# Will this change to a Trainium2 kernel pass its check?

The kernel runs 3 model parts in a row (fnetl, yuan, dsdec) on the 8 cores of one Trainium2 chip. It is written with Tile and Bass and kept as a source tree under src/, which a build step joins into one file. The check builds it, runs it in the instruction-level simulator with the race detector on, and compares the outputs with a reference. The source before the change passes.

## The change

~~~diff
--- a/src/common/exchange.py
+++ b/src/common/exchange.py
@@ -29,30 +29,35 @@
             yield
             assert not self.sems, f"{len(self.sems)} sends are missing"
             self.opened = None
-    def send(self, *parts):
+    def send(self, *parts, also=()):
         if not self.opened:
             with self.over(*(part.dst for part in parts)):
-                self._send(parts)
+                self._send(parts, also)
         else:
-            self._send(parts)
+            self._send(parts, also)
         self.tc.no_sync_barrier()
-    def _send(self, parts):
-        cc, waits = self.opened, []
-        for part in parts:
-            arrived = self.sems.pop(0)
-            if part.slot:
-                self._to_root(cc, arrived, part)
-            else:
-                waits.append((part, arrived, cc.remote_dma_broadcast_einops(part.dst, part.src, remote_sem=arrived, **part.form)))
-        for part, arrived, step in waits:
-            cc.wait_inc(arrived, step, acquire=[part.dst])
-    def _to_root(self, cc, arrived, part):
+    def _send(self, parts, also):
+        cc, parts = self.opened, [(part, self.sems.pop(0)) for part in parts]
+        rooted = [(part, arrived) for part, arrived in parts if part.slot]
+        steps = [
+            (part, arrived, cc.remote_dma_broadcast_einops(part.dst, part.src, remote_sem=arrived, **part.form))
+            for part, arrived in parts
+            if not part.slot
+        ]
+        for part, arrived, step in steps:
+            cc.wait_inc(arrived, step, acquire=[part.dst, *also], block_collective=bool(rooted))
+            also = ()
+        if rooted:
+            self._to_root(cc, rooted)
+    def _to_root(self, cc, parts):
         for arm in self.tc.SwitchCoreId([mybir.EngineType.Pool], n=ARMS):
             rank, root = place_of(arm)
             engines = get_dma_mask_from_physical(int(arm), root.phys)
-            cc.remote_dma(part.slot(rank), part.src, remote_sem=arrived, pid=root.pnc, routing_id=root.rid, dma_engine_mask=engines)
+            for part, arrived in parts:
+                cc.remote_dma(part.slot(rank), part.src, remote_sem=arrived, pid=root.pnc, routing_id=root.rid, dma_engine_mask=engines)
             if rank == 0:
-                cc.wait_inc(arrived, sum(masks_to_root(arm)), acquire=[part.dst])
+                for part, arrived in parts:
+                    cc.wait_inc(arrived, sum(masks_to_root(arm)), acquire=[part.dst])
     def on_root(self, engines):
         for arm in self.tc.SwitchCoreId(engines, n=ARMS):
             if place_of(arm)[0] == 0:
--- a/src/common/plan.py
+++ b/src/common/plan.py
@@ -93,7 +93,8 @@
     "SG": ("W9", 0, (128, 2, 320), bf),
     "Y1T0": ("W8", 0, (128, 8, 40), bf),
     "Y1T1": ("W8", 640, (128, 8, 40), bf),
-    "Y1G": ("B", 0, (40, 8, 2, 1024), bf),
+    "Y1G0": ("D", 0, (40, 8, 1024), bf),
+    "Y1G1": ("B", 0, (40, 8, 1024), bf),
     "Y1R0": ("W11", 0, (128, 1024), bf),
     "Y1R1": ("W11", 2048, (128, 1024), bf),
     "XM": ("W11", 0, (128, 16, 24), bf),
@@ -139,6 +140,6 @@
     "MX3": ("W13", 2112, (128, 2, 24), bf),
     "LNT": ("W13", 2208, (128, 5, 3), bf),
     "PD": ("W13", 2240, (128, 3), bf),
-    "LNB": ("D", 14592, (128, 512), bf),
+    "LNB": ("W1", 1536, (3, 512), bf),
 }
 
--- a/src/dsdec/stage_ffn.py
+++ b/src/dsdec/stage_ffn.py
@@ -31,7 +31,6 @@
                 nc.scalar.preload_act_table(ACTF.Silu)
                 act.hold(nc.vector, known)
                 dve.tick(nc.vector.tensor_copy(a["X4"][:], x4))
-                pe.hold(nc.sync)
             if m % 3 == 2:
                 full.append(pe.tick(ins))
         dve.chain()
--- a/src/schedule.py
+++ b/src/schedule.py
@@ -25,11 +25,13 @@
     yuan(kit)
     dsdec(kit)
     assert not kit.stream.pending, kit.stream.pending[0].key
-def gather_halves(kit, name, *more):
-    kit.exchange.send(*(gather(flat(kit.arena[f"{name}{part}"]), kit.arena[f"IN{part}"][:]) for part in range(2)), *more)
+def gather_halves(kit, name, *more, also=()):
+    halves = (gather(flat(kit.arena[f"{name}{part}"]), kit.arena[f"IN{part}"][:]) for part in range(2))
+    kit.exchange.send(*halves, *more, also=also)
 def scatter_parts(kit):
     kit.exchange.send(*(scatter(kit.arena[f"OUT{part}"][:], kit.arena[f"SUM{part}"][:]) for part in range(2)))
 def store(kit, out, rows):
+    out = out.rearrange("(r p) f -> p r f", r=8)
     for _ in kit.exchange.on_root([mybir.EngineType.SP]):
         kit.nc.sync.dma_start(out, rows)
 def fnetl(kit):
@@ -44,11 +46,11 @@
     prepare.turn_angles(kit, (0, 1))
     prepare.zero_short_block(kit)
     stage_attention.run(kit)
-    store(kit, kit.outs[0][:, :].rearrange("(r p) f -> p r f", r=8), a["Y0G"][:])
     with kit.exchange.over(*a.get("SUM0", "SUM1", "IN0", "IN1", "RATE")):
         scatter_parts(kit)
         yuan_norm.run(kit)
-        gather_halves(kit, "H2T", gather(a["LNR"][:, 80:120], a["RATE"][:]))
+        gather_halves(kit, "H2T", gather(a["LNR"][:, 80:120], a["RATE"][:]), also=[a["Y0G"][:]])
+    store(kit, kit.outs[0][:, :], a["Y0G"][:])
     yuan_ffn.run(kit)
     last_rows = [gather(a["P24"][:, part].rearrange("p m t -> p (m t)"), a[f"GX{part}"][:]) for part in range(2)]
     rows = [scatter(a[f"OUT{part}"][:], a[f"IN{part}"][:]) for part in range(2)]
@@ -62,16 +64,19 @@
     stage_queries.run(kit)
     send(scatter_tokens(a["QS"][:], a["GQ"][:]))
     stage_finish.run(kit, 0)
-    stage_attend.run(kit)
-    send(*(scatter_rows(a["CTX"][32 * b : 32 * b + 16, :], a["GC"][8 * b : 8 * b + 8]) for b in range(3)))
+    rows = [to_root(a[f"Y1R{h}"][:40, :], a[f"Y1G{h}"][:], lambda r, h=h: a[f"Y1G{h}"][:, r, :]) for h in range(2)]
+    contexts = [scatter_rows(a["CTX"][32 * b : 32 * b + 16, :], a["GC"][8 * b : 8 * b + 8]) for b in range(3)]
+    with kit.exchange.over(a["Y1G0"], *(part.dst for part in contexts)):
+        send(rows[0])
+        stage_attend.run(kit)
+        store(kit, kit.outs[1][:, :1024], a["Y1G0"][:])
+        send(*contexts)
     stage_finish.run(kit, 1)
     stage_out.run(kit)
-    y1 = a["Y1G"]
-    rows = [to_root(a[f"Y1R{h}"][:40, :], y1[:], lambda r, h=h: y1[:, r, h, :]) for h in range(2)]
-    send(gather(flat(a["OS"]), a["GO"][:]), *rows)
+    send(gather(flat(a["OS"]), a["GO"][:]), rows[1])
+    store(kit, kit.outs[1][:, 1024:], a["Y1G1"][:])
     dsdec_ffn.run(kit)
     send(*(to_root(flat(a[f"FS{part}"]), a[f"IN{part}"][:], lambda r, part=part: a[f"IN{part}"][:, r, 0:192]) for part in range(2)))
-    store(kit, kit.outs[1][:, :].rearrange("(r p) (h f) -> p r h f", r=8, h=2), y1[:])
     dsdec_finish.run(kit)
     for part in range(2):
         cols = slice(1024 * part, 1024 * part + 1024)
~~~

## Review

The change reorders sends and stores, splits Y1G into Y1G0 and Y1G1 and moves LNB in the plan, and drops a hold in stage_ffn. The question here is which offsets and shapes the plan entries have, and in which hosts Y1G and LNB are placed before the change.

~~~text
$ cat -n src/common/plan.py | sed -n '80,146p'
80	    "PTT": ("D", 0, (128, 2, 3, 320), bf),
81	    "V": ("D", 3840, (128, 3, 256), bf),
82	    "P": ("D", 5376, (128, 2, 3, 320), bf),
83	    "QK": ("D", 9216, (128, 4, 320), bf),
84	    "AB": ("D", 11776, (128, 2, 2, 320), bf),
85	    "MIX": ("D", 14336, (128, 2, 320), bf),
86	    "X2": ("W1", 0, (128, 16, 40), f32),
87	    "GT": ("W2", 0, (128, 2, 2, 320), bf),
88	    "RATE": ("W7", 0, (128, 8, 40), f32),
89	    "SQ2": ("W2", 2560, (128, 16, 40), bf),
90	    "H2T0": ("W2", 3840, (128, 8, 40), bf),
91	    "H2T1": ("W2", 4480, (128, 8, 40), bf),
92	    "HID": ("W6", 0, (128, 6, 320), bf),
93	    "SG": ("W9", 0, (128, 2, 320), bf),
94	    "Y1T0": ("W8", 0, (128, 8, 40), bf),
95	    "Y1T1": ("W8", 640, (128, 8, 40), bf),
96	    "Y1G": ("B", 0, (40, 8, 2, 1024), bf),
97	    "Y1R0": ("W11", 0, (128, 1024), bf),
98	    "Y1R1": ("W11", 2048, (128, 1024), bf),
99	    "XM": ("W11", 0, (128, 16, 24), bf),
100	    "P24": ("W7", 0, (128, 2, 8, 24), bf),
101	    "WG3": ("A", 0, (128, 16, 684), bf),
102	    "WU3": ("A", 21888, (128, 16, 684), bf),
103	    "LATT": ("B", 0, (128, 4, 3, 1024), bf),
104	    "ROTT": ("B", 24576, (128, 3, 1024), bf),
105	    "WQ3": ("D", 0, (128, 16, 384), bf),
106	    "WKV": ("D", 12288, (128, 16, 72), bf),
107	    "LAT": ("F", 0, (128, 3, 8, 512), bf),
108	    "ROT": ("F", 24576, (128, 3, 8, 64), bf),
109	    "WUK": ("H", 0, (128, 4, 256), bf),
110	    "WUV": ("H", 2048, (128, 4, 256), bf),
111	    "WUKT": ("B", 30720, (128, 2, 512), bf),
112	    "WO3": ("H", 4096, (128, 2, 2048), bf),
113	    "GX0": ("W2", 0, (128, 8, 192), bf),
114	    "GX1": ("W2", 3072, (128, 8, 192), bf),
115	    "X3T": ("W12", 0, (128, 16, 24), bf),
116	    "GO": ("OUT", 0, (128, 8, 384), bf),
117	    "X4": ("W1", 0, (128, 16, 24), f32),
118	    "DR": ("W2", 0, (128, 576), f32),
119	    "SQ3": ("W2", 2560, (128, 16, 24), bf),
120	    "H3T": ("W2", 3840, (128, 16, 24), bf),
121	    "PR": ("W6", 0, (128, 1040), bf),
122	    "PRT": ("W6", 2080, (128, 9, 96), bf),
123	    "CTX": ("W6", 3808, (128, 512), bf),
124	    "OS": ("W7", 0, (128, 16, 24), bf),
125	    "Y2T": ("W8", 0, (128, 16, 24), bf),
126	    "SG3": ("W9", 0, (128, 6, 24), bf),
127	    "GT3": ("W2", 0, (128, 2, 6, 24), f32),
128	    "FS0": ("W9", 576, (128, 8, 24), bf),
129	    "FS1": ("W9", 960, (128, 8, 24), bf),
130	    "HID3": ("W9", 1344, (128, 6, 24), bf),
131	    "Y2R0": ("W11", 0, (128, 1024), bf),
132	    "Y2R1": ("W11", 2048, (128, 1024), bf),
133	    "QS": ("OUT", 0, (24, 1224), bf),
134	    "GQ": ("OUT", 2464, (24, 1224), bf),
135	    "KT": ("W13", 0, (128, 3), bf),
136	    "GC": ("OUT", 6144, (24, 2, 512), bf),
137	    "GCT": ("W13", 1152, (128, 2, 4, 24), bf),
138	    "QB": ("W13", 1920, (128, 4, 24), bf),
139	    "MX3": ("W13", 2112, (128, 2, 24), bf),
140	    "LNT": ("W13", 2208, (128, 5, 3), bf),
141	    "PD": ("W13", 2240, (128, 3), bf),
142	    "LNB": ("D", 14592, (128, 512), bf),
143	}
~~~

The plan shows offsets are bytes: the new Y1G0 takes D 0 to 16384, over WQ3 and WKV, and LNB at W1 1536 abuts X4, which ends at 16*24*4 = 1536. The question: in what order does src/schedule.py run the stages and sends?

~~~text
$ cat -n src/schedule.py | sed -n '1,80p'
1	from concourse import mybir
2	from src.common.exchange import gather, scatter, scatter_rows, scatter_tokens, to_root
3	from src.common.kit import Kit
4	from src.dsdec import config as dsdec_config
5	from src.dsdec import loads as dsdec_loads
6	from src.dsdec import stage_attend, stage_cache, stage_enter, stage_out, stage_queries
7	from src.dsdec import stage_ffn as dsdec_ffn
8	from src.dsdec import stage_finish as dsdec_finish
9	from src.fnetl import config as fnetl_config
10	from src.fnetl import loads as fnetl_loads
11	from src.fnetl import stage_ffn, stage_norm, stage_rows
12	from src.yuan import config as yuan_config
13	from src.yuan import loads as yuan_loads
14	from src.yuan import prepare, stage_attention, stage_finish
15	from src.yuan import stage_ffn as yuan_ffn
16	from src.yuan import stage_norm as yuan_norm
17	def spec():
18	    return {**fnetl_config.SPEC, **yuan_config.SPEC, **dsdec_config.SPEC}
19	def flat(t):
20	    return t[:].rearrange("p m t -> p (m t)")
21	def run(tc, ins, outs):
22	    kit = Kit(tc, ins, outs)
23	    kit.stream.plan(fnetl_loads.plan(kit), yuan_loads.plan(kit), dsdec_loads.plan(kit))
24	    fnetl(kit)
25	    yuan(kit)
26	    dsdec(kit)
27	    assert not kit.stream.pending, kit.stream.pending[0].key
28	def gather_halves(kit, name, *more):
29	    kit.exchange.send(*(gather(flat(kit.arena[f"{name}{part}"]), kit.arena[f"IN{part}"][:]) for part in range(2)), *more)
30	def scatter_parts(kit):
31	    kit.exchange.send(*(scatter(kit.arena[f"OUT{part}"][:], kit.arena[f"SUM{part}"][:]) for part in range(2)))
32	def store(kit, out, rows):
33	    for _ in kit.exchange.on_root([mybir.EngineType.SP]):
34	        kit.nc.sync.dma_start(out, rows)
35	def fnetl(kit):
36	    stage_rows.run(kit, kit.nc.scalar.partition_id())
37	    gather_halves(kit, "X1B")
38	    stage_ffn.run(kit)
39	    scatter_parts(kit)
40	    stage_norm.run(kit)
41	def yuan(kit):
42	    a, send = kit.arena, kit.exchange.send
43	    send(gather(flat(a["ZN"]), a["GZ"][:]), to_root(a["Y0R"][:80, :], a["Y0G"][:], lambda r: a["Y0G"][:, r, :]))
44	    prepare.turn_angles(kit, (0, 1))
45	    prepare.zero_short_block(kit)
46	    stage_attention.run(kit)
47	    store(kit, kit.outs[0][:, :].rearrange("(r p) f -> p r f", r=8), a["Y0G"][:])
48	    with kit.exchange.over(*a.get("SUM0", "SUM1", "IN0", "IN1", "RATE")):
49	        scatter_parts(kit)
50	        yuan_norm.run(kit)
51	        gather_halves(kit, "H2T", gather(a["LNR"][:, 80:120], a["RATE"][:]))
52	    yuan_ffn.run(kit)
53	    last_rows = [gather(a["P24"][:, part].rearrange("p m t -> p (m t)"), a[f"GX{part}"][:]) for part in range(2)]
54	    rows = [scatter(a[f"OUT{part}"][:], a[f"IN{part}"][:]) for part in range(2)]
55	    send(*last_rows, *rows)
56	def dsdec(kit):
57	    nc, a, send = kit.nc, kit.arena, kit.exchange.send
58	    stage_cache.prepare_weights(kit)
59	    stage_cache.turn_sequence(kit, 1)
60	    stage_cache.turn_sequence(kit, 2)
61	    stage_enter.run(kit)
62	    stage_queries.run(kit)
63	    send(scatter_tokens(a["QS"][:], a["GQ"][:]))
64	    stage_finish.run(kit, 0)
65	    stage_attend.run(kit)
66	    send(*(scatter_rows(a["CTX"][32 * b : 32 * b + 16, :], a["GC"][8 * b : 8 * b + 8]) for b in range(3)))
67	    stage_finish.run(kit, 1)
68	    stage_out.run(kit)
69	    y1 = a["Y1G"]
70	    rows = [to_root(a[f"Y1R{h}"][:40, :], y1[:], lambda r, h=h: y1[:, r, h, :]) for h in range(2)]
71	    send(gather(flat(a["OS"]), a["GO"][:]), *rows)
72	    dsdec_ffn.run(kit)
73	    send(*(to_root(flat(a[f"FS{part}"]), a[f"IN{part}"][:], lambda r, part=part: a[f"IN{part}"][:, r, 0:192]) for part in range(2)))
74	    store(kit, kit.outs[1][:, :].rearrange("(r p) (h f) -> p r h f", r=8, h=2), y1[:])
75	    dsdec_finish.run(kit)
76	    for part in range(2):
77	        cols = slice(1024 * part, 1024 * part + 1024)
78	        nc.sync.dma_start(kit.outs[2][:, cols], a[f"Y2R{part}"][:24, :])
~~~

The plan puts LNB in D before the change, after WKV, and the change moves it to W1 where X2 and X4 lie. The question here is which lines of src/ name LNB, X2, X4, LNR, WQ3, WKV, Y1G or Y1R.

~~~text
$ grep -rnE 'LNB|"X2"|"X4"|LNR|WQ3|WKV|Y1G|Y1R|"LNT"' src
src/schedule.py:51:        gather_halves(kit, "H2T", gather(a["LNR"][:, 80:120], a["RATE"][:]))
src/schedule.py:69:    y1 = a["Y1G"]
src/schedule.py:70:    rows = [to_root(a[f"Y1R{h}"][:40, :], y1[:], lambda r, h=h: y1[:, r, h, :]) for h in range(2)]
src/common/norm.py:14:    nc, act, lnr = kit.nc, kit.act, kit.arena["LNR"]
src/common/plan.py:35:    "LNR": ("K", 4320, (128, 160), f32),
src/common/plan.py:86:    "X2": ("W1", 0, (128, 16, 40), f32),
src/common/plan.py:96:    "Y1G": ("B", 0, (40, 8, 2, 1024), bf),
src/common/plan.py:97:    "Y1R0": ("W11", 0, (128, 1024), bf),
src/common/plan.py:98:    "Y1R1": ("W11", 2048, (128, 1024), bf),
src/common/plan.py:105:    "WQ3": ("D", 0, (128, 16, 384), bf),
src/common/plan.py:106:    "WKV": ("D", 12288, (128, 16, 72), bf),
src/common/plan.py:117:    "X4": ("W1", 0, (128, 16, 24), f32),
src/common/plan.py:140:    "LNT": ("W13", 2208, (128, 5, 3), bf),
src/common/plan.py:142:    "LNB": ("D", 14592, (128, 512), bf),
src/fnetl/stage_rows.py:29:        s.ends(act, *a.get("PT", "VB", "VS", "CV", "SQ", "LNR", "EPS"))
src/fnetl/stage_rows.py:30:        s.ends(dve, *a.get("IDF", "CB", "VECB", "YGA", "ONES_B", "EPS", "ZERO", "CTT", "PT", "VB", "VS", "CV", "LNR"))
src/fnetl/stage_ffn.py:14:    rate = norm.over(a["LNR"][:, 80 : 80 + ROWS], KD)
src/fnetl/stage_ffn.py:92:        s.ends(pool, *a.get("CV", "STAT", "LNR"))
src/fnetl/stage_norm.py:39:        s.ends(act, *a.get("VB", "VS", "CV", "SQ", "LNR", "Y0T", "EPS", "SQ2"))
src/fnetl/stage_norm.py:40:        s.ends(dve, *a.get("VB", "VS", "CV", "LNR", "Y0T", "VECB"))
src/dsdec/stage_ffn.py:33:                dve.tick(nc.vector.tensor_copy(a["X4"][:], x4))
src/dsdec/stage_ffn.py:63:        s.ends(act, *a.get("SQ3", "LNR", "EPS", "SG3", "GT3"))
src/dsdec/stage_ffn.py:64:        s.ends(dve, *a.get("X4", "H3T", "LNR", "VECB", "SG3", "GT3", "HID3"))
src/dsdec/stage_finish.py:13:            n = dve.tick(nc.vector.tensor_tensor(a["Y2T"][:, m, :], total.rearrange("p (m t) -> p m t", m=KD // 2), a["X4"][:, m, :], ADD))
src/dsdec/stage_finish.py:23:        s.ends(dve, *a.get("X4", "Y2T"))
src/dsdec/stage_attend.py:39:            ins = nc.tensor.matmul(out, a["QP"][:rows, k, b, :], a["LNT"][:rows, k, b : b + 1], start=k == 0, stop=k == KC)
src/dsdec/stage_attend.py:90:                p, lat = prt[:MINE, t, 32 * b : 32 * b + 32], a["LNB"][:MINE, :]
src/dsdec/stage_attend.py:113:        s.ends(pe, *a.get("QP", "LATT", "ROTT", "GQ", "CB", "LNB", "M3", "KT", "LNT", "PR", "PD", "PRT", "LAT"))
src/dsdec/stage_attend.py:115:        s.ends(dve, *a.get("QP", "KT", "LNB", "GCR", "LNT", "STAT", "PR", "PD", "PRT", "CB"))
src/dsdec/loads.py:21:    out += layout.load(kit, "WQ3", "dsdec_w_q") + layout.load(kit, "WKV", "dsdec_w_kv")
src/dsdec/stage_queries.py:15:                w = a["WQ3"][:, k, first : first + count]
src/dsdec/stage_queries.py:26:            ins = nc.tensor.matmul(down, h[:, k, :], a["WKV"][:, k, :], start=k == 0, stop=k == KD - 1)
src/dsdec/stage_queries.py:47:        s.ends(pe, *a.get("SQ3", "ONES_B", "H3T", "WQ3", "WKV", "WUKT", "QB", "M3"))
src/dsdec/stage_queries.py:48:        s.ends(act, *a.get("X3T", "SQ3", "LNR", "EPS", "STAT"))
src/dsdec/stage_queries.py:49:        s.ends(dve, *a.get("X3T", "H3T", "LNR", "VECB", "QB"))
src/dsdec/new_token.py:24:        ins = nc.vector.scalar_tensor_tensor(a["LNB"][:MINE, at], piece, rate, a["GCR"][:, at], ALU.mult, ALU.mult)
src/dsdec/new_token.py:37:        nc.tensor.transpose(out[:, 4 * k : 4 * k + 3], a["LNB"][:MINE, cols(k)], a["CB"][:MINE, :MINE])
src/dsdec/new_token.py:41:    nc.vector.tensor_copy(a["LNT"][:, 0:KC, :], out.rearrange("p (k b) -> p k b", b=4)[:, :, 0:3])
src/dsdec/new_token.py:42:    return dve.tick(nc.vector.tensor_copy(a["LNT"][:64, KC, :], key))
src/yuan/stage_finish.py:8:        y, rows_out = a[f"Y1T{part}"], a[f"Y1R{part}"]
(46 lines in all)
~~~

The plan gives offsets in regions but not how regions become tiles or who guards them. The question here is where src/ defines the arena, the holds, the ticks and the chain.

~~~text
$ grep -rnE 'def |class ' src/common
src/common/evacuate.py:2:def by_receiver(kit, s, blocks, banks, product, *, per_part, tokens, after_part=None):
src/common/norm.py:4:def over(ap, blocks):
src/common/norm.py:6:def along(ap, tokens):
src/common/norm.py:8:def column_sum(kit, total, src, *, first=True, last=True):
src/common/norm.py:13:def inverse_rms(kit, total, tokens, width, rows=128):
src/common/norm.py:19:def centered(kit, full, banks, sums, gain, width=1024, tokens=80):
src/common/section.py:1:class Section:
src/common/section.py:2:    def __init__(self, kit, name):
src/common/section.py:5:    def __enter__(self):
src/common/section.py:13:    def ends(self, line, *tensors):
src/common/section.py:15:    def ends_all(self, *lines):
src/common/section.py:18:    def at(self, sem, value, tensors):
src/common/section.py:20:    def last(self):
src/common/section.py:26:    def __exit__(self, *exc):
src/common/kit.py:6:class Kit:
src/common/kit.py:7:    def __init__(self, tc, ins, outs):
src/common/kit.py:18:    def section(self, name):
src/common/kit.py:20:    def warm(self, s, bank, microseconds):
src/common/arena.py:5:class Arena:
src/common/arena.py:6:    def __init__(self, nc):
src/common/arena.py:18:    def __getitem__(self, name):
src/common/arena.py:28:    def get(self, *names):
src/common/arena.py:30:    def bank(self, i, cols, *, rows=128, at=0, dtype=mybir.dt.float32):
src/common/lines.py:1:class Line:
src/common/lines.py:2:    def __init__(self, tc, engine, name):
src/common/lines.py:6:    def tick(self, instruction):
src/common/lines.py:10:    def hold(self, engine, count=None):
src/common/lines.py:12:    def chain(self):
src/common/stream.py:5:def kilobytes(load):
src/common/stream.py:7:class Stream:
src/common/stream.py:8:    def __init__(self, tc):
src/common/stream.py:16:    def enter(self, section):
src/common/stream.py:18:    def plan(self, *lists):
src/common/stream.py:21:    def feed(self, size=None, *, until=None, after=None):
src/common/stream.py:30:    def aside(self, engine, loads):
src/common/stream.py:37:    def start(self, load):
src/common/stream.py:47:    def hold(self, engine, *keys):
src/common/constants.py:16:def tables():
src/common/constants.py:27:def own_mask(kit, row):
src/common/constants.py:32:def vec(kit, name, first=0, count=None):
(66 lines in all)
~~~

The schedule shows that the Y0G and Y1 stores lie between named stages, and the listing points to src/common/arena.py. The question: how are regions allocated and how does a new name take over bytes of an old one?

~~~text
$ cat -n src/common/arena.py | sed -n '1,50p'
1	from concourse import mybir
2	from src.common.plan import PLACES, REGIONS
3	BANK = 512
4	SIZE = {mybir.dt.bfloat16: 2, mybir.dt.float32: 4}
5	class Arena:
6	    def __init__(self, nc):
7	        self.nc, self.placed = nc, {}
8	        total = sum(REGIONS.values())
9	        nc.alloc_sbuf_tensor("arena", [128, total], mybir.dt.uint8, align_bytes=64)
10	        base = nc.sbuf_base - total
11	        self.start = {}
12	        for name, size in REGIONS.items():
13	            self.start[name] = base
14	            base += size
15	        self.touched = set()
16	        self.used = set()
17	        self.banks = [nc.alloc_psum_tensor(f"bank{i}", [128, BANK], mybir.dt.float32) for i in range(8)]
18	    def __getitem__(self, name):
19	        self.used.add(name)
20	        if name not in self.placed:
21	            region, offset, shape, dtype = PLACES[name]
22	            size = SIZE[dtype]
23	            for n in shape[1:]:
24	                size *= n
25	            assert offset + size <= REGIONS[region], (name, offset + size, REGIONS[region])
26	            self.placed[name] = self.nc.alloc_sbuf_tensor_at(name, list(shape), dtype, offset=self.start[region] + offset)
27	        return self.placed[name]
28	    def get(self, *names):
29	        return [self[name] for name in names]
30	    def bank(self, i, cols, *, rows=128, at=0, dtype=mybir.dt.float32):
31	        self.touched.add(i)
32	        whole = self.banks[i][:]
33	        return (whole if dtype == mybir.dt.float32 else whole.bitcast(dtype))[:rows, at : at + cols]
~~~

The listing shows feed, aside, start and hold in src/common/stream.py, where weight loads are probably issued. The question here is which engine starts a load and what a load waits for.

~~~text
$ cat -n src/common/stream.py | sed -n '1,60p'
1	from collections import namedtuple
2	RING = 12
3	Load = namedtuple("Load", "key target dst src")
4	Ticket = namedtuple("Ticket", "section sem value")
5	def kilobytes(load):
6	    return load.dst.free_nbytes() / 1024
7	class Stream:
8	    def __init__(self, tc):
9	        self.nc = tc.nc
10	        self.sems = [tc.alloc_semaphore(f"stream_{i}") for i in range(RING)]
11	        self.counts = [0] * RING
12	        self.turn = 0
13	        self.section = None
14	        self.pending, self.tickets = [], {}
15	        self.side, self.side_count = tc.alloc_semaphore("stream_side"), 0
16	    def enter(self, section):
17	        self.section, self.counts, self.side_count = section, [0] * RING, 0
18	    def plan(self, *lists):
19	        for loads in lists:
20	            self.pending += loads
21	    def feed(self, size=None, *, until=None, after=None):
22	        if after:
23	            after[0].hold(self.nc.sync, after[1])
24	        if until:
25	            size = sum(map(kilobytes, self.pending[: 1 + max(i for i, x in enumerate(self.pending) if x.key == until)]))
26	        while self.pending and size >= kilobytes(self.pending[0]) - 0.01:
27	            load = self.pending.pop(0)
28	            size -= kilobytes(load)
29	            self.start(load)
30	    def aside(self, engine, loads):
31	        for load in loads:
32	            engine.dma_start(load.dst, load.src).then_inc(self.side, 16)
33	        self.side_count += 16 * len(loads)
34	        for load in loads:
35	            self.section.at(self.side, self.side_count, (load.target,))
36	            self.tickets[load.key] = [Ticket(self.section, self.side, self.side_count)]
37	    def start(self, load):
38	        engine = self.nc.sync
39	        i = self.turn % RING
40	        self.turn += 1
41	        if self.counts[i]:
42	            engine.wait_ge(self.sems[i], self.counts[i])
43	        engine.dma_start(load.dst, load.src).then_inc(self.sems[i], 16)
44	        self.counts[i] += 16
45	        self.section.at(self.sems[i], self.counts[i], (load.target,))
46	        self.tickets.setdefault(load.key, []).append(Ticket(self.section, self.sems[i], self.counts[i]))
47	    def hold(self, engine, *keys):
48	        for ticket in (t for key in keys for t in self.tickets[key]):
49	            if ticket.section is self.section:
50	                engine.wait_ge(ticket.sem, ticket.value)
~~~

The change sits on dsdec/stage_ffn.py near line 33, where the X4 copy precedes the removed hold. The question here is which sync-engine work follows that hold.

~~~text
$ cat -n src/dsdec/stage_ffn.py | sed -n '1,70p'
1	from concourse import mybir
2	from src.common import norm
3	from src.common.layout import cols, zero_tail
4	from src.dsdec import small_norm
5	from src.dsdec.config import B, FT, KD
6	ACTF, MULT = mybir.ActivationFunctionType, mybir.AluOpType.mult
7	def run(kit):
8	    nc, a, pe, act, dve = kit.nc, kit.arena, kit.pe, kit.act, kit.dve
9	    with kit.section("dsdec_ffn") as s:
10	        ident, total = a["CB"][:, :128], a.bank(0, KD * B)
11	        nc.tensor.matmul(total, ident, a["X3T"][:], start=True, stop=False)
12	        kit.warm(s, 4, 3)
13	        dve.tick(zero_tail(nc.vector, a["HID3"]))
14	        for r in range(8):
15	            ins = nc.tensor.matmul(total, ident, a["GO"][:, r, :], start=False, stop=r == 7)
16	        x4 = total.rearrange("p (m t) -> p m t", m=KD)
17	        pe.hold(nc.vector, pe.tick(ins))
18	        scaled = small_norm.scaled(kit, s, x4, "dsdec_g_m")
19	        dve.hold(nc.scalar, scaled)
20	        dve.hold(nc.tensor, scaled)
21	        gates, ups = ([a.bank(bank, 3 * B).rearrange("p (m t) -> p m t", m=3) for bank in banks] for banks in ((1, 6), (2, 7)))
22	        tail, full = FT[5][1], []
23	        for m, (first, count) in enumerate(FT):
24	            at = 64 if count == tail else 0
25	            outs = (gates[m // 3][:count, m % 3, :], "WG3"), (ups[m // 3][at : at + count, m % 3, :], "WU3")
26	            for k in range(KD):
27	                for out, name in outs:
28	                    ins = nc.tensor.matmul(out, a[name][:, k, first : first + count], a["H3T"][:, k, :], start=k == 0, stop=k == KD - 1)
29	            if m == 0:
30	                known, rate = small_norm.rate(kit, x4, a.bank(5, B))
31	                nc.scalar.preload_act_table(ACTF.Silu)
32	                act.hold(nc.vector, known)
33	                dve.tick(nc.vector.tensor_copy(a["X4"][:], x4))
34	                pe.hold(nc.sync)
35	            if m % 3 == 2:
36	                full.append(pe.tick(ins))
37	        dve.chain()
38	        for half, rows, at, m in ((0, 128, 0, slice(0, 3)), (1, 128, 0, slice(0, 2)), (1, tail, 64, slice(2, 3))):
39	            pe.hold(nc.vector, full[half])
40	            blocks, count = slice(m.start + 3 * half, m.stop + 3 * half), m.stop - m.start
41	            gate, up, gated = a["GT3"][:rows, 0, blocks, :], a["GT3"][:rows, 1, blocks, :], a["SG3"][:rows, blocks, :]
42	            over = norm.over(rate[:rows], count)
43	            dve.hold(nc.scalar, dve.tick(nc.vector.tensor_tensor(gate, gates[half][:rows, m, :], over, MULT)))
44	            dve.tick(nc.vector.tensor_tensor(up, ups[half][at : at + rows, m, :], over, MULT))
45	            act.hold(nc.vector, act.tick(nc.scalar.activation(gated, gate, ACTF.Silu)))
46	            dve.chain()
47	            made = dve.tick(nc.vector.tensor_tensor(a["HID3"][:rows, blocks, :], gated, up, MULT))
48	        s.ends(pe, a["H3T"])
49	        dve.hold(nc.tensor, made)
50	        for part in range(2):
51	            out = a.bank(3 + part, KD // 2 * B).rearrange("p (m t) -> p m t", m=KD // 2)
52	            for m in range(KD // 2):
53	                for k in range(len(FT)):
54	                    w = a["WDN"][:, k, cols(KD // 2 * part + m)]
55	                    ins = nc.tensor.matmul(out[:, m, :], w, a["HID3"][:, k, :], start=k == 0, stop=k == len(FT) - 1)
56	            line, engine = (act, nc.scalar) if part else (dve, nc.vector)
57	            copy = nc.scalar.copy if part else nc.vector.tensor_copy
58	            pe.hold(engine, pe.tick(ins))
59	            line.tick(copy(a[f"FS{part}"][:], out))
60	            s.ends(line, a[f"FS{part}"])
61	        s.last()
62	        s.ends(pe, *a.get("X3T", "GO", "CB", "SQ3", "ONES_B", "WG3", "WU3", "HID3", "WDN"))
63	        s.ends(act, *a.get("SQ3", "LNR", "EPS", "SG3", "GT3"))
64	        s.ends(dve, *a.get("X4", "H3T", "LNR", "VECB", "SG3", "GT3", "HID3"))
65	        s.ends_all(pe, act, dve)
~~~

The stream shows that the planned loads go to nc.sync in plan order, so a Y0G store placed later could follow a LAT load into F. The question here is which lines feed the stream, put aside loads, or name LAT, ROT, Y0G, X2, Y1T or GC.

~~~text
$ grep -rnE 'stream\.|"LAT"|"ROT"|Y0G|X2\b|Y1T|"GC"|new_token\.|nc\.sync|from src.*loads|layout.load' src
src/schedule.py:5:from src.dsdec import loads as dsdec_loads
src/schedule.py:10:from src.fnetl import loads as fnetl_loads
src/schedule.py:13:from src.yuan import loads as yuan_loads
src/schedule.py:23:    kit.stream.plan(fnetl_loads.plan(kit), yuan_loads.plan(kit), dsdec_loads.plan(kit))
src/schedule.py:27:    assert not kit.stream.pending, kit.stream.pending[0].key
src/schedule.py:34:        kit.nc.sync.dma_start(out, rows)
src/schedule.py:43:    send(gather(flat(a["ZN"]), a["GZ"][:]), to_root(a["Y0R"][:80, :], a["Y0G"][:], lambda r: a["Y0G"][:, r, :]))
src/schedule.py:47:    store(kit, kit.outs[0][:, :].rearrange("(r p) f -> p r f", r=8), a["Y0G"][:])
src/schedule.py:66:    send(*(scatter_rows(a["CTX"][32 * b : 32 * b + 16, :], a["GC"][8 * b : 8 * b + 8]) for b in range(3)))
src/schedule.py:78:        nc.sync.dma_start(kit.outs[2][:, cols], a[f"Y2R{part}"][:24, :])
src/common/section.py:10:        self.kit.stream.enter(self)
src/common/stream.py:23:            after[0].hold(self.nc.sync, after[1])
src/common/stream.py:38:        engine = self.nc.sync
src/common/constants.py:42:    kit.stream.aside(engine, loads + extra)
src/common/constants.py:44:    nc, dve, a, hold = kit.nc, kit.dve, kit.arena, kit.stream.hold
src/common/constants.py:53:    kit.stream.hold(nc.tensor, "VECR")
src/common/plan.py:63:    "Y0G": ("F", 0, (80, 8, 1024), bf),
src/common/plan.py:86:    "X2": ("W1", 0, (128, 16, 40), f32),
src/common/plan.py:94:    "Y1T0": ("W8", 0, (128, 8, 40), bf),
src/common/plan.py:95:    "Y1T1": ("W8", 640, (128, 8, 40), bf),
src/common/plan.py:107:    "LAT": ("F", 0, (128, 3, 8, 512), bf),
src/common/plan.py:108:    "ROT": ("F", 24576, (128, 3, 8, 64), bf),
src/common/plan.py:136:    "GC": ("OUT", 6144, (24, 2, 512), bf),
src/fnetl/stage_rows.py:14:        kit.stream.feed(until="WD1")
src/fnetl/stage_ffn.py:83:        kit.stream.feed(until="CSN", after=(pe, 3))
src/fnetl/dft.py:7:    nc, a, pe, act, dve, hold = kit.nc, kit.arena, kit.pe, kit.act, kit.dve, kit.stream.hold
src/fnetl/loads.py:16:    out += [tables] + layout.load(kit, "WU1", "fnetl_w_m0up", 2)
src/fnetl/loads.py:17:    return out + layout.load(kit, "WD1", "fnetl_w_m0down", 2)
src/fnetl/stage_norm.py:15:        kit.stream.feed(16, after=(pe, full[1]))
src/dsdec/stage_enter.py:17:        kit.stream.feed(32.5, after=(pe, pe.n))
src/dsdec/stage_out.py:10:                ins = nc.tensor.transpose(turned[:, head, k, :], a["GC"][:, head, cols(k)], a["CB"][:B, :B])
src/dsdec/stage_out.py:29:        s.ends(pe, *a.get("CB", "GC", "GCT", "WUV", "WO3", "MX3"))
src/dsdec/stage_cache.py:33:        s.ends(pe, *a.get("WUK", "LAT", "ROT", "CB"))
src/dsdec/stage_cache.py:40:        tiles = [a["LAT"][:, b, t, cols(k)] for t in range(TILES)]
src/dsdec/stage_cache.py:42:    return jobs + [(a["ROTT"][:64, b, :], [a["ROT"][:, b, t, :] for t in range(TILES)], 64)]
src/dsdec/stage_cache.py:48:        s.ends(pe, *a.get("LAT", "ROT", "CB"))
src/dsdec/stage_ffn.py:34:                pe.hold(nc.sync)
src/dsdec/stage_attend.py:88:                p, lat = prt[:, t, 32 * b : 32 * b + 32], a["LAT"][:, b, t, :]
src/dsdec/stage_attend.py:97:        new_token.latent_row(kit, 5, 6)
src/dsdec/stage_attend.py:98:        made = new_token.key_column(kit, 7)
(61 lines in all)
~~~

The hits for stream feeds and X2 were cut at forty lines, so the yuan side is missing. The question here is which lines under src/yuan feed the stream or use X2, Y1T and Y0G.

~~~text
$ grep -rnE 'feed|aside|X2|Y1T|Y1R|Y0G|layout\.load|nc\.sync|section\(' src/yuan
src/yuan/stage_ffn.py:9:    with kit.section("yuan_ffn") as s:
src/yuan/stage_ffn.py:30:                kit.stream.feed(until="WO3", after=(pe, pe.tick(ins)))
src/yuan/stage_ffn.py:51:        kit.stream.feed(10.8, after=(pe, full))
src/yuan/stage_attention.py:7:    with kit.section("yuan_attention") as s:
src/yuan/stage_attention.py:10:        kit.stream.feed(until="WU", after=(pe, 2))
src/yuan/stage_finish.py:7:    with kit.section(f"yuan_finish{part}") as s:
src/yuan/stage_finish.py:8:        y, rows_out = a[f"Y1T{part}"], a[f"Y1R{part}"]
src/yuan/stage_finish.py:11:        n = dve.tick(nc.vector.tensor_tensor(y[:], bank, a["X2"][:, KZ * part : KZ * part + KZ, :], ADD))
src/yuan/stage_finish.py:21:        s.ends(dve, y, a["X2"])
src/yuan/prepare.py:25:    with kit.section("yuan_zero") as s:
src/yuan/prepare.py:31:    with kit.section("yuan_angles") as s:
src/yuan/loads.py:13:        out += layout.load(kit, place, name)
src/yuan/loads.py:14:    out += layout.load(kit, "WO", "yuan_w_o") + angles(kit)
src/yuan/loads.py:15:    gate, up = layout.load(kit, "WG", "yuan_w_gate", 4), layout.load(kit, "WU", "yuan_w_up", 4)
src/yuan/stage_norm.py:9:    with kit.section("yuan_norm") as s:
src/yuan/stage_norm.py:26:            dve.tick(nc.vector.tensor_copy(a["X2"][:, m, :], bank))
src/yuan/stage_norm.py:34:        late = a["X2"][:, :, LATE:]
src/yuan/stage_norm.py:41:        s.ends(dve, *a.get("XM", "MASK", "X2", "VECB"))
~~~

The listings showed that yuan/stage_finish.py line 11 reads X2 by part, and that stage_attend.py lines 97 to 98 call latent_row and key_column of new_token. The question: does yuan/stage_finish.py run part 1 on X2 after LNB is written, and on which byte range?

~~~text
$ cat -n src/yuan/stage_finish.py | sed -n '1,30p'
1	from concourse import mybir
2	from src.common import fold
3	from src.yuan.config import KZ, ROWS
4	ADD = mybir.AluOpType.add
5	def run(kit, part):
6	    nc, a, pe, act, dve = kit.nc, kit.arena, kit.pe, kit.act, kit.dve
7	    with kit.section(f"yuan_finish{part}") as s:
8	        y, rows_out = a[f"Y1T{part}"], a[f"Y1R{part}"]
9	        pe.hold(nc.vector, fold.receive(kit, s, part, part, first=True, place="IN"))
10	        bank = a.bank(part, 320).rearrange("p (m t) -> p m t", m=KZ)
11	        n = dve.tick(nc.vector.tensor_tensor(y[:], bank, a["X2"][:, KZ * part : KZ * part + KZ, :], ADD))
12	        dve.hold(nc.tensor, n)
13	        rows = a.bank(2 + part, 1024, rows=ROWS, dtype=mybir.dt.bfloat16)
14	        for j in range(KZ):
15	            ins = nc.tensor.transpose(rows[:, 128 * j : 128 * j + 128], y[:, j, :], a["CB"][:, :128])
16	        pe.hold(nc.scalar, pe.tick(ins))
17	        act.tick(nc.scalar.copy(rows_out[:ROWS, :], rows))
18	        s.ends(act, rows_out)
19	        s.last()
20	        s.ends(pe, y, a["CB"])
21	        s.ends(dve, y, a["X2"])
22	        s.ends_all(pe, act, dve)
~~~

X2 part 1 spans 8*40*4 = 1280 to 2560 of W1, and LNB at 1536 to 2560 is written in stage_attend before the part 1 read. The question here is which columns, rows and engine write LNB in new_token.py, and under what waits.

~~~text
$ cat -n src/dsdec/new_token.py | sed -n '1,44p'
1	from concourse import mybir
2	from src.common.layout import cols
3	from src.dsdec.config import B, DOWN, HEAD_ROW, KC, LATENT, MINE
4	ACTF, ALU, BF = mybir.ActivationFunctionType, mybir.AluOpType, mybir.dt.bfloat16
5	FIRST = 7 * DOWN
6	def latent_row(kit, first_bank, rest_bank):
7	    nc, a, pe, act, dve = kit.nc, kit.arena, kit.pe, kit.act, kit.dve
8	    down = a["GQ"][:, 2 * HEAD_ROW :]
9	    first, rest = a.bank(first_bank, FIRST, rows=MINE), a.bank(rest_bank, DOWN, rows=MINE)
10	    for r in range(8):
11	        out = first[:, DOWN * r : DOWN * r + DOWN] if r < 7 else rest
12	        ins = nc.tensor.matmul(out, a["CB"][:B, r:B:8], down, start=True, stop=True)
13	    pe.hold(nc.scalar, pe.tick(ins))
14	    total, log, rate = a["STAT"][:MINE, 48:50], a["STAT"][:MINE, 50:51], a["STAT"][:MINE, 51:52]
15	    pieces = ((slice(0, FIRST), first), (slice(FIRST, LATENT), rest[:, : LATENT - FIRST]))
16	    for j, (at, piece) in enumerate(pieces):
17	        act.tick(nc.scalar.activation(a["DR"][:MINE, at], piece, ACTF.Square, accum_out=total[:, j : j + 1]))
18	    act.hold(nc.vector)
19	    dve.hold(nc.scalar, dve.tick(nc.vector.tensor_reduce(rate, total, mybir.AxisListType.X, ALU.add)))
20	    act.tick(nc.scalar.activation(log, rate, ACTF.Ln, bias=a["EPS"][:MINE], scale=1.0 / LATENT))
21	    act.chain()
22	    act.hold(nc.vector, act.tick(nc.scalar.activation(rate, log, ACTF.Exp, scale=-0.5)))
23	    for at, piece in pieces:
24	        ins = nc.vector.scalar_tensor_tensor(a["LNB"][:MINE, at], piece, rate, a["GCR"][:, at], ALU.mult, ALU.mult)
25	    return dve.tick(ins)
26	def key_column(kit, bank):
27	    nc, a, pe, dve = kit.nc, kit.arena, kit.pe, kit.dve
28	    out = a.bank(bank, B, rows=64, dtype=BF)
29	    key = a["GQ"][:, 2 * HEAD_ROW + DOWN - 64 :]
30	    pe.hold(nc.vector, pe.tick(nc.tensor.transpose(out, key, a["CB"][:B, :B])))
31	    return dve.tick(nc.vector.tensor_copy(a["KT"][:64, :], out[:, 7:B:8]))
32	def turned(kit, made, turned_bank, key_bank):
33	    nc, a, pe, dve = kit.nc, kit.arena, kit.pe, kit.dve
34	    dve.hold(nc.tensor, made)
35	    out = a.bank(turned_bank, 4 * KC, dtype=BF)
36	    for k in range(KC):
37	        nc.tensor.transpose(out[:, 4 * k : 4 * k + 3], a["LNB"][:MINE, cols(k)], a["CB"][:MINE, :MINE])
38	    key = a.bank(key_bank, MINE, rows=64)
39	    ins = nc.tensor.matmul(key, a["M3"][:64, 0:64], a["KT"][:64, :], start=True, stop=True)
40	    pe.hold(nc.vector, pe.tick(ins))
41	    nc.vector.tensor_copy(a["LNT"][:, 0:KC, :], out.rearrange("p (k b) -> p k b", b=4)[:, :, 0:3])
42	    return dve.tick(nc.vector.tensor_copy(a["LNT"][:64, KC, :], key))
~~~

The order of LNB and X2 in the source is known. The question here is whether LNB is still needed at lines 84 to 118 of stage_attend.py and what else the section reads in D, W1 or W11.

~~~text
$ cat -n src/dsdec/stage_attend.py | sed -n '81,120p'
81	    for t in range(TILES + 1):
82	        if t % 4 == 0:
83	            line, count = moved[t // 4]
84	            line.hold(nc.tensor, count)
85	        for b in range(MINE):
86	            out = a.bank(6, 512)[32 * b : 32 * b + 32, :]
87	            if t < TILES:
88	                p, lat = prt[:, t, 32 * b : 32 * b + 32], a["LAT"][:, b, t, :]
89	            else:
90	                p, lat = prt[:MINE, t, 32 * b : 32 * b + 32], a["LNB"][:MINE, :]
91	            ins = nc.tensor.matmul(out, p, lat, start=t == 0, stop=t == TILES)
92	    return pe.tick(ins)
93	def run(kit):
94	    nc, a, pe, act, dve = kit.nc, kit.arena, kit.pe, kit.act, kit.dve
95	    with kit.section("dsdec_attend") as s:
96	        placed = place_queries(kit, (0, 1))
97	        new_token.latent_row(kit, 5, 6)
98	        made = new_token.key_column(kit, 7)
99	        kit.stream.feed(until="WD3", after=(pe, pe.n))
100	        for line, count in placed:
101	            line.hold(nc.tensor, count)
102	        counts = [scores(kit, 0)]
103	        turned = new_token.turned(kit, made, 7, 3)
104	        counts.append(scores(kit, 1))
105	        dve.hold(nc.tensor, turned)
106	        counts.append(new_score(kit))
107	        done, fresh, rate = softmax(kit, counts)
108	        pe.hold(nc.scalar, context(kit, done, fresh))
109	        dve.hold(nc.scalar)
110	        act.tick(nc.scalar.mul(a["CTX"][:ROWS, :], a.bank(6, 512, rows=ROWS), rate))
111	        s.ends(act, a["CTX"])
112	        s.last()
113	        s.ends(pe, *a.get("QP", "LATT", "ROTT", "GQ", "CB", "LNB", "M3", "KT", "LNT", "PR", "PD", "PRT", "LAT"))
114	        s.ends(act, *a.get("QP", "DR", "STAT", "EPS", "PR", "PRT"))
115	        s.ends(dve, *a.get("QP", "KT", "LNB", "GCR", "LNT", "STAT", "PR", "PD", "PRT", "CB"))
116	        s.ends_all(pe, act, dve)
~~~

The lines of schedule.py, stage_attend.py, new_token.py and stage_finish.py settle the order of LNB and X2. The question for this check: does the changed kernel fail on the X2 read of part 1?

## Verdict

1. The change moves LNB to W1 1536, splits Y1G into Y1G0 in D and Y1G1 in B, sends Y1R0 before stage_attend, and moves stores.
2. LNB, fires. X2 (plan.py line 86) fills W1 0 to 16*40*4 = 2560. Part 1 reads blocks 8 to 15 (stage_finish.py line 11, 8 blocks by plan.py line 95), so bytes 8*40*4 = 1280 to 2560. LNB takes 1536 to 1536+512*2 = 2560 on partitions 0 to 2. schedule.py runs stage_attend (line 65) before stage_finish part 1 (line 67); new_token.py line 24 writes LNB there. Before, LNB lay in D at 14592. So part 1 reads LNB's bytes as X2. X4 ends at 16*24*4 = 1536 and is clear.
3. Y1G0 over WQ3 and WKV: stage_queries ends their reads (line 47) before the send; LNB has left D. Closed.
4. Y0G's later store: the feeds in src/yuan after the attention are in stage_ffn.py lines 30 and 51, after the store. Closed against LAT.
5. The removed hold: stage_ffn.py lines 35 to 65 show no nc.sync work. Closed.
6. Open: acceptance of Y0G in also, and which message the simulator gives. Both weigh less than step 2.

Forecast: bad read.

## The check

~~~text
tile_stack_fnetl_yuan_dsdec.py: 41 modules, 1846 lines
E   concourse.bass_interp.WorkerFailure: Worker process crashed during simulation: 1 (exit code 1), 2 (exit code 1), 3 (exit code 1), 4 (exit code 1), 5 (exit code 1), 6 (exit code 1), 7 (exit code 1), 8 (exit code 1)
E   Worker 1 raised RuntimeError: Attempt to read data for sbuf tensor timed_kernel/X2_1722 (id: 80) accessed memory that's potentially conflicting with
E     - timed_kernel/LNB_3007 (debug: Some(OpDebugInfo(OpDebugInfoData { op_name: None, tensorizer_id: None, filename: Some("tile_stack_fnetl_yuan_dsdec.py"), lineno: Some(245), bass_funcname: Some("common_arena__Arena.__getitem__"), kernel_name: Some("test_tile_stack_fnetl_yuan_dsdec:timed_kernel"), 
E    [len(self.mem_ids) = 126]
E   caused by RuntimeError: in instruction I-3202: OpDebugInfo(OpDebugInfoData { op_name: None, tensorizer_id: None, filename: Some("tile_stack_fnetl_yuan_dsdec.py"), lineno: Some(1620), bass_funcname: Some("yuan_stage_finish__run"), kernel_name: Some("test_tile_stack_fnetl_yuan_dsdec:timed_kernel"), 
E   (The other workers' errors are in this exception's `raised`, and on stderr.)
1 failed
~~~

## Finding the cause

The run answered yes: the X2 read in yuan_stage_finish found bytes last written through LNB. A home for LNB's 1024 bytes is needed that is clear of Y1G0 and of the X2 bytes that part 1 reads. The question: which entries of plan.py lie in W13, and is a span of that size free between KT and GCT?

~~~text
$ grep -rnE 'W13|"W1"|"LNB"' src
src/common/plan.py:13:    "W1": 2560,
src/common/plan.py:21:    "W13": 2304,
src/common/plan.py:56:    "VS": ("W1", 0, (128, 8, 80), f32),
src/common/plan.py:86:    "X2": ("W1", 0, (128, 16, 40), f32),
src/common/plan.py:118:    "X4": ("W1", 0, (128, 16, 24), f32),
src/common/plan.py:136:    "KT": ("W13", 0, (128, 3), bf),
src/common/plan.py:138:    "GCT": ("W13", 1152, (128, 2, 4, 24), bf),
src/common/plan.py:139:    "QB": ("W13", 1920, (128, 4, 24), bf),
src/common/plan.py:140:    "MX3": ("W13", 2112, (128, 2, 24), bf),
src/common/plan.py:141:    "LNT": ("W13", 2208, (128, 5, 3), bf),
src/common/plan.py:142:    "PD": ("W13", 2240, (128, 3), bf),
src/common/plan.py:143:    "LNB": ("W1", 1536, (3, 512), bf),
src/dsdec/stage_attend.py:90:                p, lat = prt[:MINE, t, 32 * b : 32 * b + 32], a["LNB"][:MINE, :]
src/dsdec/stage_attend.py:113:        s.ends(pe, *a.get("QP", "LATT", "ROTT", "GQ", "CB", "LNB", "M3", "KT", "LNT", "PR", "PD", "PRT", "LAT"))
src/dsdec/stage_attend.py:115:        s.ends(dve, *a.get("QP", "KT", "LNB", "GCR", "LNT", "STAT", "PR", "PD", "PRT", "CB"))
src/dsdec/new_token.py:24:        ins = nc.vector.scalar_tensor_tensor(a["LNB"][:MINE, at], piece, rate, a["GCR"][:, at], ALU.mult, ALU.mult)
src/dsdec/new_token.py:37:        nc.tensor.transpose(out[:, 4 * k : 4 * k + 3], a["LNB"][:MINE, cols(k)], a["CB"][:MINE, :MINE])
~~~

The check's output prints one error of worker 1 and says that the other workers' errors are elsewhere. The question here is whether check.log shows further messages on other tensors than X2 and LNB.

~~~text
$ grep -rnE 'raised|Attempt to read|RaceCondition|SemaphoreRace|conflicting|uninitialized|timed_kernel/[A-Z0-9]+_' check.log
33:RuntimeError: Attempt to read data for sbuf tensor timed_kernel/X2_1722 (id: 80) accessed memory that's potentially conflicting with
53:RuntimeError: Attempt to read data for sbuf tensor timed_kernel/X2_1722 (id: 80) accessed memory that's potentially conflicting with
73:RuntimeError: Attempt to read data for sbuf tensor timed_kernel/X2_1722 (id: 80) accessed memory that's potentially conflicting with
93:RuntimeError: Attempt to read data for sbuf tensor timed_kernel/X2_1722 (id: 80) accessed memory that's potentially conflicting with
113:RuntimeError: Attempt to read data for sbuf tensor timed_kernel/X2_1722 (id: 80) accessed memory that's potentially conflicting with
133:RuntimeError: Attempt to read data for sbuf tensor timed_kernel/X2_1722 (id: 80) accessed memory that's potentially conflicting with
153:RuntimeError: Attempt to read data for sbuf tensor timed_kernel/X2_1722 (id: 80) accessed memory that's potentially conflicting with
173:RuntimeError: Attempt to read data for sbuf tensor timed_kernel/X2_1722 (id: 80) accessed memory that's potentially conflicting with
190:E   Worker 1 raised RuntimeError: Attempt to read data for sbuf tensor timed_kernel/X2_1722 (id: 80) accessed memory that's potentially conflicting with
191:E     - timed_kernel/LNB_3007 (debug: Some(OpDebugInfo(OpDebugInfoData { op_name: None, tensorizer_id: None, filename: Some("tile_stack_fnetl_yuan_dsdec.py"), lineno: Some(245), bass_funcname: Some("common_arena__Arena.__getitem__"), kernel_name: Some("test_tile_stack_fnetl_yuan_d
194:E   (The other workers' errors are in this exception's `raised`, and on stderr.)
~~~

The grep answered that KT, GCT, QB, MX3, LNT and PD are the W13 entries, and that 6 to 1152 is free, since KT ends at 3*2 = 6. check.log shows the X2 and LNB pair alone in its printed lines. The question is whether LNB at W13 64 lets the changed kernel pass.

The message says that a read through X2 in yuan_stage_finish found bytes last written through LNB. The change put LNB at W1 1536, ending at 1536+512*2 = 2560. X2 fills W1 0 to 16*40*4 = 2560, and stage_finish.py line 11 for part 1 reads its blocks 8 to 15, bytes 8*40*4 = 1280 to 2560. In dsdec of schedule.py, stage_attend runs between the two stage_finish parts, and new_token.py line 24 writes LNB there on partitions 0 to 2. Part 1 then reads that row as residual. The LNB line of plan.py set it off. LNB had to leave D 14592, because Y1G0 fills D. In W13, KT ends at 3*2 = 6 and GCT begins at 1152; 64+1024 = 1088 fits between.

~~~diff
--- a/src/common/plan.py
+++ b/src/common/plan.py
@@ -140,6 +140,6 @@
     "MX3": ("W13", 2112, (128, 2, 24), bf),
     "LNT": ("W13", 2208, (128, 5, 3), bf),
     "PD": ("W13", 2240, (128, 3), bf),
-    "LNB": ("W1", 1536, (3, 512), bf),
+    "LNB": ("W13", 64, (3, 512), bf),
 }
 
~~~

The kernel likely passes: LNB then shares bytes with none of the six other W13 entries, X2 stays whole until part 1 has read it, and Y1G0 keeps D, with the early sends and stores of the change kept as they are.

~~~text
tile_stack_fnetl_yuan_dsdec.py: 41 modules, 1846 lines
Relative error of output 0 in the simulator: 2.731e-03
Relative error of output 1 in the simulator: 6.372e-03
Relative error of output 2 in the simulator: 7.368e-03
1 passed
~~~

## Why

The changed plan.py put LNB at W1 1536 to 2560, inside X2, which fills W1 0 to 2560. In schedule.py, stage_attend runs between the two parts of yuan's stage_finish. There new_token.py writes LNB on three partitions, and part 1 then reads X2 blocks 8 to 15, bytes 1280 to 2560. The first run stopped in yuan_stage_finish: a read through X2 met bytes last written through LNB. The second run changed one line, LNB to W13 64, and passed, which isolates the placement; the change's other edits stayed in and are not tested singly.

To carry away: LNB, written between the two stage_finish parts, failed when placed on X2 bytes that part 1 had yet to read, and held clear of X2, in D in the source before the change and in W13 after the repair.

Read before the verdict: src/common/plan.py:80-146, src/schedule.py:1-80, src/common/arena.py:1-50, src/common/stream.py:1-60, src/dsdec/stage_ffn.py:1-70, src/yuan/stage_finish.py:1-30, src/dsdec/new_token.py:1-44, src/dsdec/stage_attend.py:81-120.
